# Will this change to a Trainium2 kernel pass its check?

The kernel runs 3 model parts in a row (pythia1b, helium, granmoe) on the 8 cores of one Trainium2 chip. It is written with Tile and Bass and kept as a source tree under src/, which a build step joins into one file. The check builds it, runs it in the instruction-level simulator with the race detector on, and compares the outputs with a reference. The source before the change passes.

## The change

~~~diff
--- a/src/common/exchange.py
+++ b/src/common/exchange.py
@@ -31,6 +31,17 @@
             else:
                 masks = (get_cc_xor_peer_info(arm.logical + r, r).peer_dma_mask for r in range(1, CORES))
                 self.cc.wait_inc(sem, 2 * sum(mask.bit_count() for mask in masks), acquire=[t[:]])
+    def probe(self, order):
+        base = self.slot
+        self.slot += 7
+        for arm in self.k.tc.SwitchCoreId([ENG.Pool], n=ARMS):
+            rank = arm.logical % CORES
+            if rank:
+                peer = get_cc_xor_peer_info(arm.logical, rank)
+                self.cc.remote_sem_update(self.cc.sems[base + rank - 1], pid=peer.peer_pid, routing_id=peer.peer_routing_id, dma_engine_mask=peer.peer_dma_mask)
+            else:
+                for r in order:
+                    self.cc.wait_inc(self.cc.sems[base + r - 1], get_cc_xor_peer_info(arm.logical + r, r).peer_dma_mask.bit_count(), block_collective=True)
     def at_home(self, *engines):
         for arm in self.k.tc.SwitchCoreId(engines, n=ARMS):
             if arm.logical % CORES == 0:
--- a/src/schedule.py
+++ b/src/schedule.py
@@ -18,7 +18,7 @@
     k.py, k.he, k.gr = PythiaPlan(k), HeliumPlan(k), GranmoePlan(k)
     targets = [*k.py.recv[LATE], *k.py.recv[EARLY], *k.py.y, k.he.last_recv, k.he.recv, k.gr.recv, k.he.rows, *k.py.rows]
     with tc.manual_schedule():
-        k.x = Exchange(k, [t[:] for t in targets], 14)
+        k.x = Exchange(k, [t[:] for t in targets], 28)
         first_rows(k)
         attention_and_late_rows(k)
         late_exchange(k)
@@ -79,12 +79,16 @@
     with Section(k) as s:
         gains = helium_norm.gains(k, s)
         gate.emit(k, s, gains, helium_norm.squares(k, s), range(4))
+        wait(k.nc.gpsimd, k.mark["g", 1])
+    k.x.probe((7, 6, 5, 4, 3, 2, 1))
     with Section(k) as s:
         gate.emit(k, s, None, None, range(4, 7))
         keys.pad(k, s)
         k.stream.run(s, helium_load.down(k))
+        wait(k.nc.gpsimd, *k.stream.last)
         k.stream.run(s, granmoe_load.cache(k, "k"))
         k.stream.run(s, granmoe_load.projections(k))
+    k.x.probe((7, 6, 5, 4, 3, 2, 1))
     with Section(k) as s:
         k.stream.run(s, granmoe_load.cache(k, "v"))
         k.stream.run(s, granmoe_load.output(k))
~~~

## Review

The diff adds Exchange.probe, which takes seven slots of self.slot per call and lets the home core wait seven times on Pool with block_collective=True. This look opens src/common/exchange.py, named in the diff, to see how slots, semaphores, the count 14 and the existing waits are set up. Which semaphores does each slot name?

~~~text
$ cat -n src/common/exchange.py | sed -n '1,60p'
1	from concourse.replica_groups import get_cc_xor_peer_info
2	from src.common.names import CORES, ENG
3	ALL = [list(range(CORES))]
4	ARMS = 128
5	class Exchange:
6	    def __init__(self, k, targets, slots):
7	        self.k = k
8	        self.guard = k.tc.collective(replica_groups=ALL, shared_outs=targets, sems=slots)
9	        self.cc = self.guard.__enter__()
10	        self.slot = 0
11	    def close(self):
12	        self.guard.__exit__(None, None, None)
13	    def send(self, dst, src, **pattern):
14	        sem = self.cc.sems[self.slot]
15	        self.slot += 1
16	        inc = self.cc.remote_dma_broadcast_einops(dst, src, remote_sem=sem, **pattern)
17	        self.cc.wait_inc(sem, inc, acquire=[dst])
18	    def scatter_parts(self, dst, src):
19	        self.send(dst, src, rearrange="R p S t -> S p R t")
20	    def gather_tiles(self, dst, src):
21	        self.send(dst, src, repeat="R p t -> S p R t")
22	    def send_home(self, t):
23	        sem = self.cc.sems[self.slot]
24	        self.slot += 1
25	        for arm in self.k.tc.SwitchCoreId([ENG.Pool], n=ARMS):
26	            rank = arm.logical % CORES
27	            if rank:
28	                peer = get_cc_xor_peer_info(arm.logical, rank)
29	                for h in range(2):
30	                    self.cc.remote_dma(t[:, h, rank], t[:, h, 0], remote_sem=sem, pid=peer.peer_pid, routing_id=peer.peer_routing_id, dma_engine_mask=peer.peer_dma_mask)
31	            else:
32	                masks = (get_cc_xor_peer_info(arm.logical + r, r).peer_dma_mask for r in range(1, CORES))
33	                self.cc.wait_inc(sem, 2 * sum(mask.bit_count() for mask in masks), acquire=[t[:]])
34	    def at_home(self, *engines):
35	        for arm in self.k.tc.SwitchCoreId(engines, n=ARMS):
36	            if arm.logical % CORES == 0:
37	                yield
~~~

The lines show self.slot indexing self.cc.sems, one slot per send and per send_home, and a home branch that waits once for twice the sum of the peers' mask bits; they do not show what a remote_sem_update adds. This look follows the second file of the diff. Where do the other exchanges stand?

~~~text
$ cat -n src/schedule.py | sed -n '1,80p'
1	from src.common import rows, setup
2	from src.common.exchange import Exchange
3	from src.common.kernel import Kernel
4	from src.common.names import ACT, ENG
5	from src.common.order import Section, wait
6	from src.granmoe import keys, load as granmoe_load, mix as granmoe_mix, norm as granmoe_norm, output, project as granmoe_project
7	from src.granmoe import rotation, scores as granmoe_scores
8	from src.granmoe.plan import Plan as GranmoePlan
9	from src.helium import down as helium_down, fold as helium_fold, gate, load as helium_load, norm as helium_norm
10	from src.helium.plan import Plan as HeliumPlan
11	from src.pythia1b import down, fold, load, mix, norm, project, scores, tables, up
12	from src.pythia1b.config import EARLY, LATE
13	from src.pythia1b.plan import Plan as PythiaPlan
14	EVEN, ODD = range(0, 16, 2), range(1, 16, 2)
15	def run(tc, ins, outs):
16	    k = Kernel(tc, ins, outs)
17	    setup.place(k)
18	    k.py, k.he, k.gr = PythiaPlan(k), HeliumPlan(k), GranmoePlan(k)
19	    targets = [*k.py.recv[LATE], *k.py.recv[EARLY], *k.py.y, k.he.last_recv, k.he.recv, k.gr.recv, k.he.rows, *k.py.rows]
20	    with tc.manual_schedule():
21	        k.x = Exchange(k, [t[:] for t in targets], 14)
22	        first_rows(k)
23	        attention_and_late_rows(k)
24	        late_exchange(k)
25	        helium(k)
26	        granmoe(k)
27	        ends(k)
28	        k.x.close()
29	    k.arena.close()
30	def first_rows(k):
31	    weights = load.weights(k)
32	    setup.early(k)
33	    with Section(k) as s:
34	        load.rows(k, s)
35	        k.stream.batch(s, k.small[0], k.vectors[0].loads(), k.nc.scalar)
36	        k.stream.batch(s, k.small[1], k.vectors[1].loads() + load.angles(k) + granmoe_load.angles(k), k.nc.sync)
37	        k.stream.run(s, weights)
38	        norm.emit(k, s)
39	    load.residual(k)
40	    project.emit(k)
41	    rotation.emit(k)
42	def attention_and_late_rows(k):
43	    p = k.py
44	    with Section(k) as s:
45	        k.stream.run(s, helium_load.gate_up(k, 0))
46	        scores.emit(k, s)
47	        up.tiles(k, s, LATE, (0, 1, 2))
48	        mix.turn(k, s, LATE)
49	        up.tiles(k, s, LATE, (3,))
50	        mix.values(k, s, LATE)
51	        up.tiles(k, s, LATE, (4,))
52	        mix.turn(k, s, EARLY)
53	        up.tiles(k, s, LATE, (5,))
54	        mix.values(k, s, EARLY)
55	        up.tiles(k, s, LATE, (6, 7))
56	        s.frees(k.mark["scores"], p.q, p.k)
57	    with Section(k) as s:
58	        tables.residual(k, s)
59	    for j, which in enumerate((EVEN, ODD)):
60	        with Section(k) as s:
61	            down.tiles(k, s, LATE, which)
62	        k.x.scatter_parts(p.recv[LATE][j][:], p.part[LATE][j][:])
63	def late_exchange(k):
64	    p = k.py
65	    with Section(k) as s:
66	        up.tiles(k, s, EARLY, (0, 1, 2))
67	        fold.tile(k, s, LATE, 0)
68	    k.x.gather_tiles(p.y[0][:], p.own[LATE][0][:])
69	    with Section(k) as s:
70	        fold.tile(k, s, LATE, 1)
71	    k.x.gather_tiles(p.y[1][:], p.own[LATE][1][:])
72	    with Section(k) as s:
73	        up.tiles(k, s, EARLY, (3, 4))
74	        wait(k.nc.sync, k.mark["hid", EARLY, 4])
75	        k.stream.run(s, helium_load.gate_up(k, 1))
76	        up.tiles(k, s, EARLY, (5, 6, 7))
77	        k.nc.scalar.preload_act_table(ACT.Sqrt)
78	def helium(k):
79	    with Section(k) as s:
80	        gains = helium_norm.gains(k, s)
~~~

The earlier look left open what a remote_sem_update adds and what block_collective does to the wait; both names come from the diff. This look searches the library for them. In which files and lines are remote_sem_update and block_collective defined?

~~~text
$ grep -rnE 'remote_sem_update|block_collective' lib/concourse
(library or docs, not printed)
~~~

The library grep pointed to tile.py lines 607 to 806 for block_collective and line 1217 for remote_sem_update; schedule.py lines 15 to 80 stopped before the probes, so their place remains open. This look reads the rest of src/schedule.py. Which exchanges precede and follow the two probes, and in which order?

~~~text
$ cat -n src/schedule.py | sed -n '78,150p'
78	def helium(k):
79	    with Section(k) as s:
80	        gains = helium_norm.gains(k, s)
81	        gate.emit(k, s, gains, helium_norm.squares(k, s), range(4))
82	    with Section(k) as s:
83	        gate.emit(k, s, None, None, range(4, 7))
84	        keys.pad(k, s)
85	        k.stream.run(s, helium_load.down(k))
86	        k.stream.run(s, granmoe_load.cache(k, "k"))
87	        k.stream.run(s, granmoe_load.projections(k))
88	    with Section(k) as s:
89	        k.stream.run(s, granmoe_load.cache(k, "v"))
90	        k.stream.run(s, granmoe_load.output(k))
91	        helium_down.tiles(k, s, range(8))
92	    k.x.send(k.he.last_recv[:], k.he.last[:], repeat="R p d t -> S p R d t")
93	    with Section(k) as s:
94	        helium_down.tiles(k, s, range(8, 16))
95	        output.zeros(k, s)
96	    k.x.send(k.he.recv[:], k.he.part[:], rearrange="R p (S a) t -> S p R a t")
97	def granmoe(k):
98	    p = k.py
99	    with Section(k) as s:
100	        down.tiles(k, s, EARLY, EVEN)
101	    k.x.scatter_parts(p.recv[EARLY][0][:], p.part[EARLY][0][:])
102	    with Section(k) as s:
103	        keys.pairs(k, s, range(12))
104	        down.tiles(k, s, EARLY, ODD[:3])
105	        h, squared = granmoe_norm.rows(k, s)
106	        rows.turn(k, s, p.own[LATE], p.rows[LATE])
107	        down.tiles(k, s, EARLY, ODD[3:4])
108	        root = granmoe_norm.root(k, s, squared)
109	        there = granmoe_project.emit(k, s, h, root)
110	        down.tiles(k, s, EARLY, ODD[4:5])
111	        new = granmoe_project.turn(k, s, there)
112	        down.tiles(k, s, EARLY, ODD[5:6])
113	        there = granmoe_scores.emit(k, s)
114	        down.tiles(k, s, EARLY, ODD[6:8])
115	    k.x.scatter_parts(p.recv[EARLY][1][:], p.part[EARLY][1][:])
116	    k.x.send_home(p.rows[LATE])
117	    rows.store(k, [ENG.SP], [(k.nc.sync, p.rows[LATE], k.outs[0], 192)])
118	    with Section(k) as s:
119	        there = granmoe_mix.turn(k, s, there)
120	        there = granmoe_mix.values(k, s, there, new)
121	        output.project(k, s, there)
122	    k.x.send(k.gr.recv[:], k.gr.part[:], repeat="R p n -> S p R n")
123	    with Section(k) as s:
124	        marks = [helium_fold.tile(k, s, j) for j in range(2)]
125	        rows.turn(k, s, k.he.own, k.he.rows, *marks)
126	    k.x.send_home(k.he.rows)
127	def ends(k):
128	    p = k.py
129	    with Section(k) as s:
130	        fold.tile(k, s, EARLY, 0)
131	    with Section(k) as s:
132	        there = fold.tile(k, s, EARLY, 1)
133	        rows.turn(k, s, p.own[EARLY], p.rows[EARLY], there)
134	    k.x.send_home(p.rows[EARLY])
135	    with Section(k) as s:
136	        output.finish(k, s)
137	    k.nc.scalar.dma_start(out=k.outs[2][:, :], in_=k.gr.rows[:])
138	    rows.store(k, [ENG.SP, ENG.Activation], [(k.nc.sync, k.he.rows, k.outs[1], 0), (k.nc.scalar, p.rows[EARLY], k.outs[0], 0)])
~~~

The library grep named tile.py lines 734 to 806 as the body of wait_inc with block_collective; the diff passes that argument. This look reads those lines. Does such a wait execute on Pool, and does it hold later sends?

~~~text
$ cat -n lib/concourse/tile.py | sed -n '730,809p'
(library or docs, not printed)
~~~

The diff adds wait(k.nc.gpsimd, k.mark["g", 1]) and wait(k.nc.gpsimd, *k.stream.last). This look greps src for where these names are set and for other Pool work and semaphores. Which lines set stream.last and semaphores, and which lines hold gpsimd work?

~~~text
$ grep -rnE 'gpsimd|mark\["g"|stream\.last|\.last\b|\bsems?\b|semaphore|at_home|send_home|ENG\.Pool' src
src/schedule.py:92:    k.x.send(k.he.last_recv[:], k.he.last[:], repeat="R p d t -> S p R d t")
src/schedule.py:116:    k.x.send_home(p.rows[LATE])
src/schedule.py:126:    k.x.send_home(k.he.rows)
src/schedule.py:134:    k.x.send_home(p.rows[EARLY])
src/common/stream.py:7:        self.last = [None] * LANES
src/common/stream.py:13:        wait(queue, self.last[i])
src/common/stream.py:14:        self.last[i] = self.lanes[i].up(queue.dma_start(out=dst, in_=src), by=16)
src/common/stream.py:15:        s.frees(self.last[i], tensor)
src/common/stream.py:16:        return self.last[i]
src/common/order.py:3:        self.name, self.sem = name, tc.alloc_semaphore(name)
src/common/order.py:9:            inst.wait_op(after[0].sem, after[1] - after[0].entry, "sem-ge")
src/common/order.py:10:        inst.then_inc(self.sem, by)
src/common/order.py:19:            engine.wait_ge(count.sem, value - count.entry)
src/common/order.py:23:        self.k, self.done, self.last, self.constants = k, {}, {}, {}
src/common/order.py:37:            before = self.last.get((t.name, count.name))
src/common/order.py:38:            self.last[t.name, count.name] = (count, max(value, before[1] if before else 0), t)
src/common/order.py:44:            for count, value, t in self.last.values():
src/common/order.py:45:                self.done.setdefault((count.sem, value - count.entry), []).append(t[:])
src/common/order.py:48:                    self.done.setdefault((count.sem, count.n - count.entry), [])
src/common/constants.py:3:    nc.gpsimd.memset(t, 1.0)
src/common/constants.py:5:    nc.gpsimd.affine_select(out=t, in_=t, pattern=[[-1, n]], compare_op=ALU.is_equal, fill=0.0, base=0, channel_multiplier=1)
src/common/constants.py:7:    nc.gpsimd.memset(t, 0.0)
src/common/constants.py:8:    nc.gpsimd.affine_select(out=t, in_=t, pattern=[[-1, 2 * rows]], compare_op=ALU.is_ge, fill=-1e30, base=0, channel_multiplier=1)
src/common/constants.py:10:    nc.gpsimd.memset(t, 0.0)
src/common/constants.py:12:    nc.gpsimd.affine_select(out=t, in_=t, pattern=[[-1, n]], compare_op=ALU.not_equal, fill=-1.0, base=-half, channel_multiplier=1)
src/common/constants.py:13:    nc.gpsimd.affine_select(out=t, in_=t, pattern=[[-1, n]], compare_op=ALU.not_equal, fill=1.0, base=half, channel_multiplier=1)
src/common/rows.py:13:    for _ in k.x.at_home(*engines):
src/common/exchange.py:8:        self.guard = k.tc.collective(replica_groups=ALL, shared_outs=targets, sems=slots)
src/common/exchange.py:14:        sem = self.cc.sems[self.slot]
src/common/exchange.py:16:        inc = self.cc.remote_dma_broadcast_einops(dst, src, remote_sem=sem, **pattern)
src/common/exchange.py:17:        self.cc.wait_inc(sem, inc, acquire=[dst])
src/common/exchange.py:22:    def send_home(self, t):
src/common/exchange.py:23:        sem = self.cc.sems[self.slot]
src/common/exchange.py:25:        for arm in self.k.tc.SwitchCoreId([ENG.Pool], n=ARMS):
src/common/exchange.py:30:                    self.cc.remote_dma(t[:, h, rank], t[:, h, 0], remote_sem=sem, pid=peer.peer_pid, routing_id=peer.peer_routing_id, dma_engine_mask=peer.peer_dma_mask)
src/common/exchange.py:33:                self.cc.wait_inc(sem, 2 * sum(mask.bit_count() for mask in masks), acquire=[t[:]])
src/common/exchange.py:34:    def at_home(self, *engines):
src/pythia1b/load.py:12:    src = k.ins["pythia1b_x"][:, bass.ds(k.nc.gpsimd.partition_id() * 256, 256)]
src/pythia1b/load.py:13:    k.nc.gpsimd.dma_start(out=k.py.xc[:], in_=src.rearrange("(t p) n -> p t n", p=P))
src/granmoe/rotation.py:5:    nc.gpsimd.memset(p.sel[:], 0.0)
(47 lines in all)
~~~

The waits with block_collective=True run on Pool and hold later sends of the collective; the probes stand before the late he exchanges, after lines 81 and 87, and twelve slot users are listed, so 12 plus 2 times 7 gives 26 of 28. Line 5 of src/schedule.py imports Section and wait from src/common/order.py. How does a Section order the added Pool waits and what do its counters clear or rebase?

~~~text
$ cat -n src/common/order.py | sed -n '1,75p'
1	class Count:
2	    def __init__(self, tc, name):
3	        self.name, self.sem = name, tc.alloc_semaphore(name)
4	        self.n = 0
5	        self.entry = 0
6	        self.seen = {}
7	    def up(self, inst, after=None, by=1):
8	        if after is not None and after[1] > after[0].entry:
9	            inst.wait_op(after[0].sem, after[1] - after[0].entry, "sem-ge")
10	        inst.then_inc(self.sem, by)
11	        self.n += by
12	        return self, self.n
13	def wait(engine, *marks):
14	    for mark in marks:
15	        if mark is None:
16	            continue
17	        count, value = mark
18	        if value > count.entry and value > count.seen.get(engine, 0):
19	            engine.wait_ge(count.sem, value - count.entry)
20	            count.seen[engine] = value
21	class Section:
22	    def __init__(self, k):
23	        self.k, self.done, self.last, self.constants = k, {}, {}, {}
24	    def __enter__(self):
25	        for count in self.k.counts:
26	            count.entry = count.n
27	            count.seen = {}
28	        self.guard = self.k.tc.tile_critical(done=self.done)
29	        self.guard.__enter__()
30	        self.banks = {}
31	        self.k.section = self
32	        return self
33	    def frees(self, mark, *tensors):
34	        count, value = mark
35	        assert value > count.entry, "a mark from before this section"
36	        for t in tensors:
37	            before = self.last.get((t.name, count.name))
38	            self.last[t.name, count.name] = (count, max(value, before[1] if before else 0), t)
39	    def __exit__(self, *exc):
40	        if exc[0] is None:
41	            for bank in self.banks.values():
42	                if bank.free is not None and bank.free[1] > bank.free[0].entry:
43	                    self.frees(bank.free, bank.tensor)
44	            for count, value, t in self.last.values():
45	                self.done.setdefault((count.sem, value - count.entry), []).append(t[:])
46	            for count in self.k.counts:
47	                if count.n > count.entry:
48	                    self.done.setdefault((count.sem, count.n - count.entry), [])
49	            if self.done:
50	                self.done[next(iter(self.done))].extend(t[:] for t in self.constants.values())
51	            self.k.section = None
52	        return self.guard.__exit__(*exc)
~~~

The diff adds a wait on k.mark["g", 1] and the first probe precedes keys.pad in the next Section. This look lists where marks and Pool operations are defined in src.

~~~text
$ grep -rnE 'mark\[|def pad|k\.pool|ENG\.|Semaphore|Count\(|Counts?\b|stream\.|partition_id|nc\.gpsimd' src
src/schedule.py:35:        k.stream.batch(s, k.small[0], k.vectors[0].loads(), k.nc.scalar)
src/schedule.py:36:        k.stream.batch(s, k.small[1], k.vectors[1].loads() + load.angles(k) + granmoe_load.angles(k), k.nc.sync)
src/schedule.py:37:        k.stream.run(s, weights)
src/schedule.py:45:        k.stream.run(s, helium_load.gate_up(k, 0))
src/schedule.py:56:        s.frees(k.mark["scores"], p.q, p.k)
src/schedule.py:74:        wait(k.nc.sync, k.mark["hid", EARLY, 4])
src/schedule.py:75:        k.stream.run(s, helium_load.gate_up(k, 1))
src/schedule.py:85:        k.stream.run(s, helium_load.down(k))
src/schedule.py:86:        k.stream.run(s, granmoe_load.cache(k, "k"))
src/schedule.py:87:        k.stream.run(s, granmoe_load.projections(k))
src/schedule.py:89:        k.stream.run(s, granmoe_load.cache(k, "v"))
src/schedule.py:90:        k.stream.run(s, granmoe_load.output(k))
src/schedule.py:117:    rows.store(k, [ENG.SP], [(k.nc.sync, p.rows[LATE], k.outs[0], 192)])
src/schedule.py:138:    rows.store(k, [ENG.SP, ENG.Activation], [(k.nc.sync, k.he.rows, k.outs[1], 0), (k.nc.scalar, p.rows[EARLY], k.outs[0], 0)])
src/common/stream.py:1:from src.common.order import Count, wait
src/common/stream.py:6:        self.lanes = [Count(k.tc, f"lane{i}") for i in range(LANES)]
src/common/order.py:1:class Count:
src/common/constants.py:3:    nc.gpsimd.memset(t, 1.0)
src/common/constants.py:5:    nc.gpsimd.affine_select(out=t, in_=t, pattern=[[-1, n]], compare_op=ALU.is_equal, fill=0.0, base=0, channel_multiplier=1)
src/common/constants.py:7:    nc.gpsimd.memset(t, 0.0)
src/common/constants.py:8:    nc.gpsimd.affine_select(out=t, in_=t, pattern=[[-1, 2 * rows]], compare_op=ALU.is_ge, fill=-1e30, base=0, channel_multiplier=1)
src/common/constants.py:10:    nc.gpsimd.memset(t, 0.0)
src/common/constants.py:12:    nc.gpsimd.affine_select(out=t, in_=t, pattern=[[-1, n]], compare_op=ALU.not_equal, fill=-1.0, base=-half, channel_multiplier=1)
src/common/constants.py:13:    nc.gpsimd.affine_select(out=t, in_=t, pattern=[[-1, n]], compare_op=ALU.not_equal, fill=1.0, base=half, channel_multiplier=1)
src/common/exchange.py:25:        for arm in self.k.tc.SwitchCoreId([ENG.Pool], n=ARMS):
src/common/kernel.py:4:from src.common.order import Count
src/common/kernel.py:11:        self.pe, self.act, self.dve, self.pool = (Count(tc, n) for n in ("pe", "act", "dve", "pool"))
src/common/kernel.py:13:        self.small = [Count(tc, f"small{i}") for i in range(5)]
src/common/kernel.py:14:        self.counts = [self.pe, self.act, self.dve, self.pool, *self.small, *self.stream.lanes]
src/pythia1b/mix.py:13:    done = transpose.into(k, bank, pairs, Q, k.mark["p", 2 * half], k.mark["p", 2 * half + 1])
src/pythia1b/mix.py:22:    k.mark["pt", half] = there
src/pythia1b/mix.py:28:        done = matmul.group(k, bank, bank.f[:, 0:HALF], pairs, k.mark["pt", half])
src/pythia1b/mix.py:30:    k.mark["mix", half] = there
src/pythia1b/norm.py:5:    wait(k.nc.vector, k.mark["x", i])
src/pythia1b/norm.py:6:    k.mark["stats"] = k.dve.up(k.nc.vector.bn_stats(out=k.py.stats[:, i, c, :], in_=k.py.x[i][:, 512 * c:512 * c + 512]))
src/pythia1b/norm.py:9:    m = k.dve.up(nc.vector.bn_aggr(out=p.mv[:, i, 0:2], in_=p.stats[:, i]), after=k.mark["stats"])
src/pythia1b/up.py:12:    k.mark["hid", half, f] = bank.free
src/pythia1b/scores.py:22:        k.mark["p", i], k.mark["scores"] = there, done
src/pythia1b/load.py:7:        k.mark["x", i] = k.stream.batch(s, k.small[2 + i], [(p.x[i], p.x[i][:], x[i * P:(i + 1) * P, :])], k.nc.scalar)
src/pythia1b/load.py:12:    src = k.ins["pythia1b_x"][:, bass.ds(k.nc.gpsimd.partition_id() * 256, 256)]
(58 lines in all)
~~~

order.py shows counters rebased to count.entry in each Section and a done map for each counter that rose; wait_ge is emitted only if the mark lies above entry. The last hunk places the first probe just before a Section with keys.pad, named in the diff. What does keys.pad write, and with which engine and waits?

~~~text
$ cat -n src/granmoe/keys.py | sed -n '1,50p'
1	from src.common import evacuate
2	from src.common.names import P
3	from src.common.order import wait
4	from src.granmoe.config import PAIRS, TILES
5	def pair(k, s, i):
6	    nc, p = k.nc, k.gr
7	    bank = k.banks.next(s)
8	    wait(nc.tensor, bank.free)
9	    for j, n in TILES:
10	        src = p.keys[j][:, 2 * i:2 * i + 2, :].rearrange("p b e -> p (b e)")
11	        inst = nc.tensor.matmul(bank.f[:, P * j:P * j + n], lhsT=src, rhs=k.use(k.ident)[:, 0:n], start=True, stop=True)
12	    done = k.pe.up(inst)
13	    there = evacuate.copy(k, nc.scalar if i % 2 else nc.vector, bank, done, p.kt[:, i, 0:320], bank.f[:, 0:320])
14	    s.frees(done, *p.keys)
15	    s.frees(there, p.kt)
16	def pad(k, s):
17	    t = k.gr.keys[2]
18	    s.frees(k.pool.up(k.nc.gpsimd.memset(t[64:128], 0.0)), t)
19	def pairs(k, s, which):
20	    for i in which:
21	        pair(k, s, i)
~~~

The previous lines did not show the setting of the mark "g", since that grep was cut. This look searches the constants, setup and pool names that the section and diff use. Where is the g mark set?

~~~text
$ grep -rnE 'k\.pool|"g"|collective|arena\.|def (place|early|constant|run|batch)|constants|\.pad|alloc_|seen|keys\.' src
src/schedule.py:15:def run(tc, ins, outs):
src/schedule.py:29:    k.arena.close()
src/schedule.py:84:        keys.pad(k, s)
src/schedule.py:103:        keys.pairs(k, s, range(12))
src/common/arena.py:28:    def place(self, region, at, name, shape, dtype, phases):
src/common/arena.py:38:        return self.nc.alloc_sbuf_tensor_at(name, shape, dtype, offset=self.base + lo)
src/common/banks.py:4:        self.tensor = nc.alloc_psum_tensor(f"bank{i}", [P, 512], F32)
src/common/stream.py:17:    def batch(self, s, count, loads, queue):
src/common/stream.py:22:    def run(self, s, loads):
src/common/order.py:3:        self.name, self.sem = name, tc.alloc_semaphore(name)
src/common/order.py:6:        self.seen = {}
src/common/order.py:18:        if value > count.entry and value > count.seen.get(engine, 0):
src/common/order.py:20:            count.seen[engine] = value
src/common/order.py:23:        self.k, self.done, self.last, self.constants = k, {}, {}, {}
src/common/order.py:27:            count.seen = {}
src/common/order.py:50:                self.done[next(iter(self.done))].extend(t[:] for t in self.constants.values())
src/common/setup.py:1:from src.common import constants
src/common/setup.py:4:def place(k):
src/common/setup.py:5:    place = k.arena.place
src/common/setup.py:12:def early(k):
src/common/setup.py:15:    constants.identity(nc, k.ident[:])
src/common/setup.py:19:    constants.swap_matrix(nc, k.swap[:], 32)
src/common/setup.py:20:    constants.causal_mask(nc, k.mask[:], 96)
src/common/vectors.py:8:        place = k.arena.place
src/common/exchange.py:8:        self.guard = k.tc.collective(replica_groups=ALL, shared_outs=targets, sems=slots)
src/common/kernel.py:21:            self.section.constants[constant.name] = constant
src/pythia1b/plan.py:5:        a = k.arena.place
src/granmoe/plan.py:5:        a = k.arena.place
src/granmoe/keys.py:18:    s.frees(k.pool.up(k.nc.gpsimd.memset(t[64:128], 0.0)), t)
src/build.py:175:    def needs(a, b, seen):  # whether loading a needs b loaded first
src/build.py:176:        seen.add(a)
src/build.py:177:        return any(x == b or (x not in seen and needs(x, b, seen)) for x in LOADED[a].strong - {a})
src/build.py:181:    def place(name):
src/helium/gate.py:15:    wait(nc.vector, up, root, k.mark.get(("g", f % 2)))
src/helium/gate.py:22:    k.mark["g", f % 2] = there
src/helium/plan.py:5:        a = k.arena.place
~~~

Slot allocation for 28 slots is requested through tc.collective in exchange.py line 8; the limits of semaphores are not yet shown. This look searches tile.py for the checks on remote_sem_update, wait_inc and the slots. Which lines limit the count?

~~~text
$ grep -rnE 'out of semaphores|never (waited|announced)|num_sems|_SEMS|in flight|outstanding|max_sem|descriptor ring|ring (is )?full' lib/concourse/tile.py
(library or docs, not printed)
~~~

keys.py lines 16 to 18 show a Pool memset of keys[2]; gate.py line 22 sets the mark g for f % 2. The grep for a slot limit in tile.py gave ring and in-flight text at lines 656 and 1497 and no limit on slots. The first library grep placed remote_sem_update at tile.py line 1217. What orders one update to a peer semaphore?

~~~text
$ cat -n lib/concourse/tile.py | sed -n '1210,1289p'
(library or docs, not printed)
~~~

tile.py lines 1217 to 1248 show a signal without data, in the issue order of the collective and after its entry barrier; they do not show the amount it adds to the semaphore. That amount, the descriptor ring, the semaphore limit and the arena placement stay open. Does the changed kernel pass the check?

## Verdict

1. The change adds two probes: peers signal the home core, and the home core waits on Pool. It also adds Pool waits at the end of one Section and inside the next.
2. Slots: exchange.py lines 14-15 and 23-24 take one slot per exchange. schedule.py shows 12 exchanges; with 2 times 7 probe slots that makes 26 of 28. Each probe slot has one sending rank and one wait, so no second increment meets it on those lines.
3. Deadlock by order: tile.py lines 746-774 say that the executing wait holds later sends of the same collective. The scatters and gathers at schedule.py lines 62-71 stand ahead of both probes, and the sends at lines 92 and 96 behind. A peer sends its signal without waiting for a later send of home, so no cycle appears.
4. Pool order: keys.py line 18 puts the memset of keys[2] on Pool, now behind the first probe at home and before the wait on stream.last. order.py lines 13-20 only add a wait; no old wait is removed.
5. Count: the wait uses the bit count of the peer mask, and the sender passes the mask for the same pair. The increment of remote_sem_update was not read, so this is open; a smaller increment would hang. It likely matches, as send_home counts mask bits for each transfer.
6. Ring use, the semaphore limit and the placement of keys[2] are also open, and weigh less. Passing is most likely.

Forecast: passes.

## The check

~~~text
tile_stack_pythia1b_helium_granmoe.py: 48 modules, 1320 lines
Relative error of output 0 in the simulator: 4.121e-03
Relative error of output 1 in the simulator: 4.894e-03
Relative error of output 2 in the simulator: 5.016e-03
1 passed
~~~

## What the pass rests on

The check passed, so the change holds in the simulator; the run does not say why. In the diff, each peer signals its own slot, base + rank - 1, and home waits on the seven slots one after another. This patch gives all seven peers the first slot, sems[base], and the seven waits of home the same slot. Does the check fail, and with which message, once seven senders share a slot?

In Exchange.probe each peer increments a slot of its own, so each of the seven waits of home can be met by the signal of one peer alone. With sems[base] for every sender and every wait, the totals still agree, but nothing orders the seven peers with one another. The first wait, meant for rank 7, can then be met by whichever peer signals first.

~~~diff
--- a/src/common/exchange.py
+++ b/src/common/exchange.py
@@ -38,10 +38,10 @@
             rank = arm.logical % CORES
             if rank:
                 peer = get_cc_xor_peer_info(arm.logical, rank)
-                self.cc.remote_sem_update(self.cc.sems[base + rank - 1], pid=peer.peer_pid, routing_id=peer.peer_routing_id, dma_engine_mask=peer.peer_dma_mask)
+                self.cc.remote_sem_update(self.cc.sems[base], pid=peer.peer_pid, routing_id=peer.peer_routing_id, dma_engine_mask=peer.peer_dma_mask)
             else:
                 for r in order:
-                    self.cc.wait_inc(self.cc.sems[base + r - 1], get_cc_xor_peer_info(arm.logical + r, r).peer_dma_mask.bit_count(), block_collective=True)
+                    self.cc.wait_inc(self.cc.sems[base], get_cc_xor_peer_info(arm.logical + r, r).peer_dma_mask.bit_count(), block_collective=True)
     def at_home(self, *engines):
         for arm in self.k.tc.SwitchCoreId(engines, n=ARMS):
             if arm.logical % CORES == 0:
~~~

The build likely accepts the kernel, and the race detector should then stop the run with a SemaphoreRace on the shared slot of a probe, since increments of unordered peers can meet the first wait of the home core.

~~~text
tile_stack_pythia1b_helium_granmoe.py: 48 modules, 1320 lines
E   concourse.bass_interp.WorkerRaceCondition: Worker process crashed during simulation: 1 (exit code 1)
E   Worker 1 raised bass_rust.SemaphoreRace: Pool (I-1716) waits for semaphore $122 collective_4_88 >= 8, which can be met by core 2 (I-1720) (incremented it to 16) and also by core 3 (I-1721) (incremented it to 80): on hardware the wait may pass after either.
1 failed
~~~

## Why

In src/common/exchange.py, each call of Exchange.probe gives each of the seven peers its own slot, sems[base + rank - 1], and home waits on each slot once, so one sender alone can meet each wait. The changed kernel passed. With sems[base] for all seven senders and waits, the race detector raised SemaphoreRace: Pool's wait for collective_4_88 >= 8 could be met by core 2 and also by core 3. That run isolates the separate slots; neither run isolates the added Pool waits or the place of the probes in the schedule.

To carry away: in these runs one wait per single-sender slot held, as did send_home's single wait for the whole count of seven peers on a shared slot, while a wait for part of the count on a shared slot failed.

Read before the verdict: src/common/exchange.py:1-60, src/schedule.py:1-80, src/schedule.py:78-150, lib/concourse/tile.py:730-809, src/common/order.py:1-75, src/granmoe/keys.py:1-50, lib/concourse/tile.py:1210-1289.
